# Will this change to a Trainium2 kernel pass its check?

The kernel runs 3 model parts in a row (internlm, longf, tinymoe) on the 8 cores of one Trainium2 chip. It is written with Tile and Bass and kept as a source tree under src/, which a build step joins into one file. The check builds it, runs it in the instruction-level simulator with the race detector on, and compares the outputs with a reference. The source before the change passes.

## The change

~~~diff
--- a/src/schedule.py
+++ b/src/schedule.py
@@ -1,4 +1,3 @@
-import re
 from contextlib import ExitStack
 from src import score
 from src.common.exchange import exchange
@@ -37,11 +36,10 @@
     def connect(self, outs, sends, stream=None, spare=0):
         self.links.close()
         self.link = self.links.enter_context(exchange(self.k.tc, outs, sends, stream, spare))
-    def play(self, words):
-        for word in words.split():
-            name, numbers, mark = re.fullmatch(r"([A-Za-z])(\d*)(?:@(\d+))?", word).groups()
-            self.mark = mark and int(mark)
-            self.steps[name](*map(int, numbers))
+    def play(self, steps):
+        for step in steps:
+            self.mark = step.after
+            self.steps[step.name](*step.numbers)
     def load(self, loads):
         self.k.stream.load(loads, self.mark)
     def begin(self):
@@ -50,17 +48,17 @@
     def internlm(self):
         k, p = self.k, self.one
         return {
-            "I": lambda: self.load(loads1.output_loads(k, p)),
-            "R": lambda i: tokens1.statistics(k, p, i, self.pool_core),
-            "F": lambda i: tokens1.flip_tokens(k, p, i),
-            "G": lambda c: tokens1.fold_gain(k, p, c),
-            "J": lambda i, q: qkv1.project(k, p, i, range(q * QUARTER, (q + 1) * QUARTER)),
-            "K": lambda i: qkv1.flip_heads(k, p, i),
-            "S": lambda i: attention1.weigh(k, p, i),
-            "T": lambda i: attention1.flip_weights(k, p, i),
-            "V": lambda i: attention1.mix_values(k, self.link, p, i),
-            "O": lambda i: output1.project_out(k, self.link, p, i),
-            "U": lambda *tiles: output1.store_output(k, self.link, p, tiles),
+            "load_w_o": lambda: self.load(loads1.output_loads(k, p)),
+            "stats": lambda i: tokens1.statistics(k, p, i, self.pool_core),
+            "flip": lambda i: tokens1.flip_tokens(k, p, i),
+            "fold": lambda c: tokens1.fold_gain(k, p, c),
+            "project": lambda i, q: qkv1.project(k, p, i, range(q * QUARTER, (q + 1) * QUARTER)),
+            "flip_heads": lambda i: qkv1.flip_heads(k, p, i),
+            "weigh": lambda i: attention1.weigh(k, p, i),
+            "flip_weights": lambda i: attention1.flip_weights(k, p, i),
+            "mix": lambda i: attention1.mix_values(k, self.link, p, i),
+            "output": lambda i: output1.project_out(k, self.link, p, i),
+            "store": lambda *tiles: output1.store_output(k, self.link, p, tiles),
         }
     def longf(self):
         k, p = self.k, self.two
@@ -95,28 +93,28 @@
             lambda: own.finish(k, self.link, p),
         )
         return {
-            "x": lambda n: k.marks.pass_by(k.nc.tensor, n),
-            "C": lambda: k.consts.late(),
-            "y": lambda n: keep_warm(k.nc, k.flips.take("warm", [P, 512], F32)[:], p.w_o[:, 0, 0:512], 2 * n),
-            "N": lambda: near.constants(k, p),
-            "g": lambda n: near.spread_norm(k, p, n),
-            "X": lambda j: tokens2.flip_tokens(k, p, self.one, j),
-            "P": lambda j: qkv2.project(k, p, j),
-            "H": lambda j: qkv2.flip_heads(k, p, j),
-            "Q": lambda n: (near_links, last_links)[n](),
-            "q": lambda: self.load(loads2.head_loads(k, p, self.pool_core)),
-            "b": lambda: self.load(loads2.bias_loads(k, p, self.core)),
-            "r": lambda: self.load(loads2.row_loads(k, p)),
-            "B": lambda: self.load(loads2.step_bias_loads(k, p)),
-            "W": lambda: loads2.load_own_rows(k, p, self.one),
-            "w": lambda j: attention2.weigh(k, p, tile(j)),
-            "t": lambda j: attention2.flip_weights(k, p, tile(j)),
-            "v": lambda j: attention2.mix_values(k, p, tile(j), p.mix[:, j * 128 : (j + 1) * 128]),
-            "a": lambda n: near_attention[n](),
-            "n": lambda n: near_steps[n](),
-            "o": lambda n: own_steps[n](),
-            "u": lambda f: own.lift(k, p, f),
-            "d": lambda s: own.lower(k, p, s),
+            "mark": lambda n: k.marks.pass_by(k.nc.tensor, n),
+            "late_consts": lambda: k.consts.late(),
+            "warm": lambda n: keep_warm(k.nc, k.flips.take("warm", [P, 512], F32)[:], p.w_o[:, 0, 0:512], 2 * n),
+            "near_consts": lambda: near.constants(k, p),
+            "spread_norm": lambda n: near.spread_norm(k, p, n),
+            "flip2": lambda j: tokens2.flip_tokens(k, p, self.one, j),
+            "project2": lambda j: qkv2.project(k, p, j),
+            "flip_heads2": lambda j: qkv2.flip_heads(k, p, j),
+            "links": lambda n: (near_links, last_links)[n](),
+            "load_heads": lambda: self.load(loads2.head_loads(k, p, self.pool_core)),
+            "load_biases": lambda: self.load(loads2.bias_loads(k, p, self.core)),
+            "load_rows": lambda: self.load(loads2.row_loads(k, p)),
+            "load_step_biases": lambda: self.load(loads2.step_bias_loads(k, p)),
+            "load_own": lambda: loads2.load_own_rows(k, p, self.one),
+            "weigh2": lambda j: attention2.weigh(k, p, tile(j)),
+            "flip_weights2": lambda j: attention2.flip_weights(k, p, tile(j)),
+            "mix2": lambda j: attention2.mix_values(k, p, tile(j), p.mix[:, j * 128 : (j + 1) * 128]),
+            "near_attend": lambda n: near_attention[n](),
+            "near": lambda n: near_steps[n](),
+            "own": lambda n: own_steps[n](),
+            "own_lift": lambda f: own.lift(k, p, f),
+            "own_lower": lambda s: own.lower(k, p, s),
         }
     def tinymoe(self):
         k, p = self.k, self.three
@@ -145,21 +143,21 @@
             lambda: self.link.collect(lambda: (own.store_output(k, self.two), output3.store(k, p))),
         )
         return {
-            "M": lambda: self.load(loads3.small_loads(k, p)),
-            "E": lambda x: self.load(loads3.lift_loads(k, p, x)),
-            "Y": lambda x: self.load(loads3.lower_loads(k, p, x)),
-            "m": lambda n: token_steps[n](),
-            "L": lift,
-            "A": gate,
-            "D": lower,
-            "e": step,
-            "Z": lambda n: last_steps[n](),
+            "load_small": lambda: self.load(loads3.small_loads(k, p)),
+            "load_lift": lambda x: self.load(loads3.lift_loads(k, p, x)),
+            "load_lower": lambda x: self.load(loads3.lower_loads(k, p, x)),
+            "tokens3": lambda n: token_steps[n](),
+            "lift": lift,
+            "gate": gate,
+            "lower": lower,
+            "expert": step,
+            "finish": lambda n: last_steps[n](),
         }
 def run(tc, ins, outs, stack):
     with tc.manual_schedule():
         s = Schedule(Program(tc, ins, outs, stack))
         s.begin()
-        for words in (score.INTERNLM, score.CROSSING, score.LONGF, score.TINYMOE):
-            s.play(words)
+        for steps in (score.INTERNLM, score.CROSSING, score.LONGF, score.TINYMOE):
+            s.play(steps)
         s.links.close()
 
--- a/src/score.py
+++ b/src/score.py
@@ -1,22 +1,83 @@
-INTERNLM = """
-R0 F0 G0 R1 I G1 b r E0 J00 J01 F1 J02 J03 R2
-q J10 J11 K0 J12 F2 S0 J13 R3
-J20 T0 J21 K1 V0 J22 F3 S1 J23 R4 C
-J30 T1 J31 K2 V1 J32 F4 S2 J33
-J40 T2 J41 K3 V2 J42 S3 J43 y3 T3
-K4 V3 O1 O2 S4 O3
-"""
-CROSSING = """
-Q0 X0 P0 H0 X1 P1 H1 N
-"""
-LONGF = """
-X2 U123 P2 H2 a0 n0 T4 a1 a2 V4 O0 g0 g1 w0
-n1 x2 E1@2 y2
-n2 n3 n4 n5 O4 w1 n6 B M g2 g3 t0 v0 W n7 Q1 E2@3 Y0@3 U40 Y1@3 y2
-"""
-TINYMOE = """
-m0 m1 X3 L00 t1 P3 L01 v1 m2 H3 L02 w2 L03 A0 E3 t2 w3 L10 v2 L11 L12 t3 L13 A1 v3 Y2 E4 o0
-D0 Y3 e2 Y4 o1 e3 o2 e4
-u0 u1 u2 d0 d1 d2 d3 d4 d5 o3 D4 Z0 o4 Z1 Z2
-"""
+from typing import NamedTuple
+class Step(NamedTuple):
+    name: str
+    numbers: tuple
+    after: int | None
+def step(name):
+    return lambda *numbers, after=None: Step(name, numbers, after)
+stats = step("stats")
+flip = step("flip")
+fold = step("fold")
+load_w_o = step("load_w_o")
+project = step("project")
+flip_heads = step("flip_heads")
+weigh = step("weigh")
+flip_weights = step("flip_weights")
+mix = step("mix")
+output = step("output")
+store = step("store")
+late_consts = step("late_consts")
+near_consts = step("near_consts")
+flip2 = step("flip2")
+project2 = step("project2")
+flip_heads2 = step("flip_heads2")
+links = step("links")
+load_own = step("load_own")
+weigh2 = step("weigh2")
+flip_weights2 = step("flip_weights2")
+mix2 = step("mix2")
+near_attend = step("near_attend")
+near = step("near")
+own = step("own")
+own_lift = step("own_lift")
+own_lower = step("own_lower")
+spread_norm = step("spread_norm")
+mark = step("mark")
+warm = step("warm")
+load_heads = step("load_heads")
+load_biases = step("load_biases")
+load_rows = step("load_rows")
+load_step_biases = step("load_step_biases")
+load_small = step("load_small")
+tokens3 = step("tokens3")
+lift = step("lift")
+gate = step("gate")
+lower = step("lower")
+expert = step("expert")
+finish = step("finish")
+load_lift = step("load_lift")
+load_lower = step("load_lower")
+INTERNLM = (
+    stats(0), flip(0), fold(0), stats(1), load_w_o(), fold(1), load_biases(), load_rows(), load_lift(0),
+    project(0, 0), project(0, 1), flip(1), project(0, 2), project(0, 3), stats(2),
+    load_heads(), project(1, 0), project(1, 1), flip_heads(0), project(1, 2), flip(2), weigh(0), project(1, 3),
+    stats(3),
+    project(2, 0), flip_weights(0), project(2, 1), flip_heads(1), mix(0), project(2, 2), flip(3), weigh(1),
+    project(2, 3), stats(4), late_consts(),
+    project(3, 0), flip_weights(1), project(3, 1), flip_heads(2), mix(1), project(3, 2), flip(4), weigh(2),
+    project(3, 3),
+    project(4, 0), flip_weights(2), project(4, 1), flip_heads(3), mix(2), project(4, 2), weigh(3), project(4, 3),
+    warm(3), flip_weights(3),
+    flip_heads(4), mix(3), output(1), output(2), weigh(4), output(3),
+)
+CROSSING = (
+    links(0), flip2(0), project2(0), flip_heads2(0), flip2(1), project2(1), flip_heads2(1), near_consts(),
+)
+LONGF = (
+    flip2(2), store(1, 2, 3), project2(2), flip_heads2(2), near_attend(0), near(0), flip_weights(4), near_attend(1),
+    near_attend(2), mix(4), output(0), spread_norm(0), spread_norm(1), weigh2(0),
+    near(1), mark(2), load_lift(1, after=2), warm(2),
+    near(2), near(3), near(4), near(5), output(4), weigh2(1), near(6), load_step_biases(), load_small(),
+    spread_norm(2), spread_norm(3), flip_weights2(0), mix2(0), load_own(), near(7), links(1), load_lift(2, after=3),
+    load_lower(0, after=3), store(4, 0), load_lower(1, after=3), warm(2),
+)
+TINYMOE = (
+    tokens3(0), tokens3(1), flip2(3), lift(0, 0), flip_weights2(1), project2(3), lift(0, 1), mix2(1), tokens3(2),
+    flip_heads2(3), lift(0, 2), weigh2(2), lift(0, 3), gate(0), load_lift(3), flip_weights2(2), weigh2(3), lift(1, 0),
+    mix2(2), lift(1, 1), lift(1, 2), flip_weights2(3), lift(1, 3), gate(1), mix2(3), load_lower(2), load_lift(4),
+    own(0),
+    lower(0), load_lower(3), expert(2), load_lower(4), own(1), expert(3), own(2), expert(4),
+    own_lift(0), own_lift(1), own_lift(2), own_lower(0), own_lower(1), own_lower(2), own_lower(3), own_lower(4),
+    own_lower(5), own(3), lower(4), finish(0), own(4), finish(1), finish(2),
+)
 
--- a/src/tinymoe/loads.py
+++ b/src/tinymoe/loads.py
@@ -1,6 +1,5 @@
 from src.common.stream import Load
 from src.common.types import P
-from src.tinymoe.config import STEPS, WIDTH
 PIECES = 2
 def small_loads(k, plan):
     yield Load(plan.gates, plan.gates[:], k.ins["tinymoe_gates"][:, :])
@@ -16,9 +15,5 @@
         yield from pieces(tile, tile[:].rearrange("p (s b) n -> p s (b n)", b=2), src)
 def lower_loads(k, plan, x):
     tile = plan.down[x]
-    src = k.ins["tinymoe_w_down"][x, :, :].rearrange("(s p) n -> p s n", p=P)
-    size = WIDTH // PIECES
-    for c in range(PIECES):
-        columns = slice(c * size, (c + 1) * size)
-        yield Load(tile, tile[:, :, columns], src[:, :, columns])
+    yield from pieces(tile, tile[:], k.ins["tinymoe_w_down"][x, :, :].rearrange("(s p) n -> p s n", p=P))
 
~~~

## Review

The change renames the score's letters to named steps and rewrites lower_loads in src/tinymoe/loads.py to use pieces. This read is to find out how pieces splits a tile and a source, and on which axis, compared with the old column halves.

~~~text
$ cat -n src/tinymoe/loads.py | sed -n '1,40p'
1	from src.common.stream import Load
2	from src.common.types import P
3	from src.tinymoe.config import STEPS, WIDTH
4	PIECES = 2
5	def small_loads(k, plan):
6	    yield Load(plan.gates, plan.gates[:], k.ins["tinymoe_gates"][:, :])
7	    yield Load(plan.gain, plan.gain[:], k.ins["tinymoe_g_m"][:].rearrange("(s p b) -> p s b", p=P, b=2), "gpsimd")
8	def pieces(tile, out, src):
9	    size = out.shape[1] // PIECES
10	    for c in range(PIECES):
11	        rows = slice(c * size, (c + 1) * size)
12	        yield Load(tile, out[:, rows, :], src[:, rows, :])
13	def lift_loads(k, plan, x):
14	    for name, tile in (("gate", plan.gate[x]), ("up", plan.up[x])):
15	        src = k.ins[f"tinymoe_w_{name}"][x, :, :].rearrange("(s p b) n -> p s (b n)", p=P, b=2)
16	        yield from pieces(tile, tile[:].rearrange("p (s b) n -> p s (b n)", b=2), src)
17	def lower_loads(k, plan, x):
18	    tile = plan.down[x]
19	    src = k.ins["tinymoe_w_down"][x, :, :].rearrange("(s p) n -> p s n", p=P)
20	    size = WIDTH // PIECES
21	    for c in range(PIECES):
22	        columns = slice(c * size, (c + 1) * size)
23	        yield Load(tile, tile[:, :, columns], src[:, :, columns])
~~~

The change replaces the word parser by Step tuples. This read is to find out what each letter in src/schedule.py calls before the change, and what mark is passed to the stream by load.

~~~text
$ cat -n src/schedule.py | sed -n '1,80p'
1	import re
2	from contextlib import ExitStack
3	from src import score
4	from src.common.exchange import exchange
5	from src.common.pe import keep_warm
6	from src.common.program import Program
7	from src.common.types import F32, P
8	from src.internlm import attention as attention1
9	from src.internlm import loads as loads1
10	from src.internlm import output as output1
11	from src.internlm import qkv as qkv1
12	from src.internlm import tokens as tokens1
13	from src.internlm.config import STEPS as STEPS1
14	from src.internlm.config import TILES as TILES1
15	from src.internlm.plan import Plan as Plan1
16	from src.longf import attention as attention2
17	from src.longf import loads as loads2
18	from src.longf import near, own
19	from src.longf import qkv as qkv2
20	from src.longf import tokens as tokens2
21	from src.longf.plan import Plan as Plan2
22	from src.tinymoe import experts as experts3
23	from src.tinymoe import loads as loads3
24	from src.tinymoe import output as output3
25	from src.tinymoe import tokens as tokens3
26	from src.tinymoe.pipeline import Pipeline
27	from src.tinymoe.plan import Plan as Plan3
28	QUARTER = STEPS1 // 4
29	LATER_SENDS = 14
30	class Schedule:
31	    def __init__(self, k):
32	        self.k, self.core, self.pool_core = k, k.nc.sync.partition_id(), k.nc.gpsimd.partition_id()
33	        self.one, self.two, self.three = Plan1(k), Plan2(k), Plan3(k)
34	        self.links = ExitStack()
35	        self.link = self.mark = None
36	        self.steps = self.internlm() | self.longf() | self.tinymoe()
37	    def connect(self, outs, sends, stream=None, spare=0):
38	        self.links.close()
39	        self.link = self.links.enter_context(exchange(self.k.tc, outs, sends, stream, spare))
40	    def play(self, words):
41	        for word in words.split():
42	            name, numbers, mark = re.fullmatch(r"([A-Za-z])(\d*)(?:@(\d+))?", word).groups()
43	            self.mark = mark and int(mark)
44	            self.steps[name](*map(int, numbers))
45	    def load(self, loads):
46	        self.k.stream.load(loads, self.mark)
47	    def begin(self):
48	        self.load(loads1.first_loads(self.k, self.one))
49	        self.connect([t[:] for t in self.one.mix_all[:-1] + self.one.y_all[1:-1]], 3 * TILES1 - 5, spare=LATER_SENDS)
50	    def internlm(self):
51	        k, p = self.k, self.one
52	        return {
53	            "I": lambda: self.load(loads1.output_loads(k, p)),
54	            "R": lambda i: tokens1.statistics(k, p, i, self.pool_core),
55	            "F": lambda i: tokens1.flip_tokens(k, p, i),
56	            "G": lambda c: tokens1.fold_gain(k, p, c),
57	            "J": lambda i, q: qkv1.project(k, p, i, range(q * QUARTER, (q + 1) * QUARTER)),
58	            "K": lambda i: qkv1.flip_heads(k, p, i),
59	            "S": lambda i: attention1.weigh(k, p, i),
60	            "T": lambda i: attention1.flip_weights(k, p, i),
61	            "V": lambda i: attention1.mix_values(k, self.link, p, i),
62	            "O": lambda i: output1.project_out(k, self.link, p, i),
63	            "U": lambda *tiles: output1.store_output(k, self.link, p, tiles),
64	        }
65	    def longf(self):
66	        k, p = self.k, self.two
67	        def near_links():
68	            last = (self.one.mix_all[-1], self.one.y_all[-1], self.one.y_all[0])
69	            self.connect([t[:] for t in (p.near_mix_all, p.near_parts, p.near_sum, *last)], 8, "near")
70	        def last_links():
71	            arrivals = (p.mix_all, p.midT_all, p.parts, self.three.parts, self.three.y_all)
72	            self.connect([t[:] for t in arrivals], 6, "last")
73	        group = attention2.near_group()
74	        tile = attention2.tile_group
75	        near_steps = (
76	            lambda: near.begin_projection(k, p, self.one),
77	            lambda: near.end_projection(k, p),
78	            lambda: near.flip_mid(k, p),
79	            lambda: near.lift(k, p),
80	            lambda: near.begin_lower(k, p),
~~~

Old lower_loads halves the last axis of down, while pieces halves axis 1. An odd length there would leave its last block unloaded. This read is to find out the sizes in src/tinymoe/config.py.

~~~text
$ cat -n src/tinymoe/config.py | sed -n '1,20p'
1	TOKENS = 96
2	WIDTH = 1536
3	SOURCE_WIDTH = 768
4	EXPERTS = 5
5	HIDDEN = 512
6	STEPS = WIDTH // 128
7	HIDDEN_STEPS = HIDDEN // 128
8	COLUMNS = WIDTH // 8
9	BANK_COLUMNS = 512
10	EPS = 1e-6
~~~

src/schedule.py line 27 imports the plan that holds down from src/tinymoe/plan.py. This read is to find out the shape of down, its offsets and lifetimes and the neighbours there.

~~~text
$ cat -n src/tinymoe/plan.py | sed -n '1,60p'
1	from src.common.arena import A, B, C, D
2	from src.common.memory import GATHERED, WORK, WORK_END, Y_ALL
3	from src.common.types import BF16, CORES, F32, P
4	from src.tinymoe.config import COLUMNS, EXPERTS, HIDDEN, HIDDEN_STEPS, SOURCE_WIDTH, STEPS, TOKENS, WIDTH
5	MATRIX = 12_288
6	PLACES = (
7	    (A, "attn1-moe", A + 2 * MATRIX, "attn1-moe"),
8	    (B, "load-moe", B + 2 * MATRIX, "load-moe"),
9	    (C + MATRIX, "ffn2-moe", C, "moe"),
10	    (A, "moe2", A + 2 * MATRIX, "moe2"),
11	    (B, "moe2", B + 2 * MATRIX, "moe2"),
12	)
13	class Plan:
14	    def __init__(self, k):
15	        a = k.arena
16	        self.gate, self.up, self.down = [], [], []
17	        for lift, lift_life, lower, lower_life in PLACES:
18	            self.gate.append(a.sbuf("gate", [P, STEPS, HIDDEN], BF16, lift, lift_life))
19	            self.up.append(a.sbuf("up", [P, STEPS, HIDDEN], BF16, lift + MATRIX, lift_life))
20	            self.down.append(a.sbuf("down", [P, HIDDEN_STEPS, WIDTH], BF16, lower, lower_life))
21	        s = k.area(Y_ALL, Y_ALL + 12_288)
22	        self.hT = s.take("hT", [P, STEPS, TOKENS], BF16, "moe-moe2")
23	        self.root = s.take("root3", [P, TOKENS], F32, "moe-moe2")
24	        self.factor = s.take("factor", [P, EXPERTS, TOKENS], F32, "moe-moe2")
25	        self.gated = s.ring("gated", [P, HIDDEN_STEPS, TOKENS], F32, 2, "moe-moe2")
26	        self.lifted = s.ring("lifted", [P, HIDDEN_STEPS, TOKENS], F32, 2, "moe-moe2")
27	        self.hidden = s.ring("hidden3", [P, HIDDEN_STEPS, TOKENS], BF16, 2, "moe-moe2")
28	        s = k.area(WORK + 13_824, WORK_END - 1760)
29	        self.mean_square = s.take("mean_square3", [TOKENS, 1], F32, "moe")
30	        self.scale = s.take("scale3", [TOKENS, 1], F32, "moe")
31	        self.high = s.take("high", [TOKENS, 1], BF16, "moe")
32	        self.low = s.take("low", [TOKENS, 1], F32, "moe")
33	        self.scales = s.take("scales", [TOKENS, 2, TOKENS], BF16, "moe")
34	        self.junk = a.sbuf("junk3", [TOKENS, SOURCE_WIDTH], BF16, D, "moe")
35	        s = k.area(Y_ALL - 256, Y_ALL)
36	        self.gain = s.take("gain3", [P, STEPS // 2, 2], BF16, "attn2-moe2")
37	        self.gates = s.take("gates", [TOKENS, EXPERTS], BF16, "attn2-moe2")
38	        s = k.area(GATHERED, GATHERED + 10_240)
39	        self.parts = s.take("parts3", [TOKENS, CORES, COLUMNS], F32, "ffn2-out")
40	        self.y_all = s.take("y3_all", [TOKENS, CORES, COLUMNS], BF16, "ffn2-out")
41	        self.total = s.take("total3", [TOKENS, COLUMNS], BF16, "ffn2-out")
42	        self.part = a.sbuf("part3", [TOKENS, WIDTH], F32, C, "moe2-out")
~~~

down has HIDDEN_STEPS in the middle, 512 // 128 = 4, so pieces makes two halves of 2 blocks. Both forms yield Load objects from src.common.stream, whose queues and waits are unseen. This read is to find out how src/common/stream.py splits loads over queues and what after marks do.

~~~text
$ cat -n src/common/stream.py | sed -n '1,80p'
1	from dataclasses import dataclass
2	from itertools import cycle, groupby
3	from typing import Any
4	@dataclass(frozen=True)
5	class Load:
6	    tile: Any
7	    out: Any
8	    src: Any
9	    queue: str = "sync"
10	class Stream:
11	    def __init__(self, tc, marks, ring=48, soft=8):
12	        self.tc, self.nc, self.marks, self.count = tc, tc.nc, marks, 0
13	        self.hard = cycle([tc.alloc_semaphore(f"stream_{n}") for n in range(ring)])
14	        self.soft = cycle([tc.alloc_semaphore(f"soft_{n}") for n in range(soft)])
15	    def load(self, loads, mark=None):
16	        for _, group in groupby(loads, key=lambda load: id(load.tile)):
17	            group = [(next(self.soft if load.queue == "gpsimd" else self.hard), load) for load in group]
18	            self.count += 1
19	            with self.tc.tile_critical(name=f"load_{self.count}", done={(sem, 16): [load.tile] for sem, load in group}):
20	                if mark is not None:
21	                    self.marks.hold(getattr(self.nc, group[0][1].queue), mark)
22	                for sem, load in group:
23	                    getattr(self.nc, load.queue).dma_start(out=load.out, in_=load.src).then_inc(sem, 16)
~~~

src/schedule.py line 22 imports src/tinymoe/experts.py. This read is to find out which engine reads down, in which order, and how far the reads span.

~~~text
$ cat -n src/tinymoe/experts.py | sed -n '1,50p'
1	from src.common.pe import chain
2	from src.common.types import ALU, F32, FN, P
3	from src.tinymoe.config import BANK_COLUMNS, EXPERTS, HIDDEN_STEPS, STEPS, TOKENS, WIDTH
4	def lift_banks(k, count=2):
5	    return [k.lifts.take("lift", [P, HIDDEN_STEPS, TOKENS], F32) for _ in range(count)]
6	def lift_matrix(k, plan, w, bank, steps):
7	    for f in steps:
8	        last = chain(k.nc, bank[:, f, :], [(w[:, s, f * P : (f + 1) * P], plan.hT[:, s, :]) for s in range(STEPS)])
9	    return last
10	def lift(k, plan, x, quarter, sums):
11	    which, half = divmod(quarter, 2)
12	    if half == 0:
13	        sums += lift_banks(k, 1)
14	    lift_matrix(k, plan, (plan.gate, plan.up)[which][x], sums[which], (2 * half, 2 * half + 1))
15	def gate(k, plan, x, sums):
16	    nc = k.nc
17	    gated, lifted, hidden = plan.gated.take(), plan.lifted.take(), plan.hidden.take()
18	    wide = [P, HIDDEN_STEPS, TOKENS]
19	    nc.vector.tensor_tensor(gated[:], sums[0][:], plan.root[:].unsqueeze(1).to_broadcast(wide), ALU.mult)
20	    nc.scalar.activation(gated[:], gated[:], FN.Silu)
21	    nc.vector.tensor_tensor(lifted[:], sums[1][:], plan.factor[:, x, :].unsqueeze(1).to_broadcast(wide), ALU.mult)
22	    nc.vector.tensor_tensor(hidden[:], gated[:], lifted[:], ALU.mult)
23	    return hidden
24	def lower(k, plan, x, hidden, sums):
25	    for f in range(HIDDEN_STEPS):
26	        for c, bank in enumerate(sums):
27	            columns = plan.down[x][:, f, c * BANK_COLUMNS : (c + 1) * BANK_COLUMNS]
28	            first, last = (x, f) == (0, 0), (x, f) == (EXPERTS - 1, HIDDEN_STEPS - 1)
29	            end = k.nc.tensor.matmul(bank[:], lhsT=hidden[:, f, :], rhs=columns, start=first, stop=last)
30	    return end
31	def output_banks(k):
32	    return [k.arena.psum("down3", [TOKENS, BANK_COLUMNS], F32, bank) for bank in (1, 6, 7)][: WIDTH // BANK_COLUMNS]
~~~

Lines 1 to 80 of src/schedule.py gave the letters of the first part. This read is to find out the letters of the other two parts and whether the renamed keys map to the same calls.

~~~text
$ cat -n src/schedule.py | sed -n '80,159p'
80	            lambda: near.begin_lower(k, p),
81	            lambda: near.lower(k, self.link, p),
82	            lambda: near.sum_parts(k, self.link, p),
83	            lambda: near.finish(k, p),
84	        )
85	        near_attention = (
86	            lambda: attention2.weigh(k, p, group),
87	            lambda: attention2.flip_weights(k, p, group),
88	            lambda: (attention2.mix_values(k, p, group, p.near_mix[:]), attention2.gather_near(self.link, p)),
89	        )
90	        own_steps = (
91	            lambda: attention2.scatter_own(self.link, p),
92	            lambda: own.project(k, p),
93	            lambda: own.gather_mid(k, self.link, p),
94	            lambda: own.scatter_parts(self.link, p),
95	            lambda: own.finish(k, self.link, p),
96	        )
97	        return {
98	            "x": lambda n: k.marks.pass_by(k.nc.tensor, n),
99	            "C": lambda: k.consts.late(),
100	            "y": lambda n: keep_warm(k.nc, k.flips.take("warm", [P, 512], F32)[:], p.w_o[:, 0, 0:512], 2 * n),
101	            "N": lambda: near.constants(k, p),
102	            "g": lambda n: near.spread_norm(k, p, n),
103	            "X": lambda j: tokens2.flip_tokens(k, p, self.one, j),
104	            "P": lambda j: qkv2.project(k, p, j),
105	            "H": lambda j: qkv2.flip_heads(k, p, j),
106	            "Q": lambda n: (near_links, last_links)[n](),
107	            "q": lambda: self.load(loads2.head_loads(k, p, self.pool_core)),
108	            "b": lambda: self.load(loads2.bias_loads(k, p, self.core)),
109	            "r": lambda: self.load(loads2.row_loads(k, p)),
110	            "B": lambda: self.load(loads2.step_bias_loads(k, p)),
111	            "W": lambda: loads2.load_own_rows(k, p, self.one),
112	            "w": lambda j: attention2.weigh(k, p, tile(j)),
113	            "t": lambda j: attention2.flip_weights(k, p, tile(j)),
114	            "v": lambda j: attention2.mix_values(k, p, tile(j), p.mix[:, j * 128 : (j + 1) * 128]),
115	            "a": lambda n: near_attention[n](),
116	            "n": lambda n: near_steps[n](),
117	            "o": lambda n: own_steps[n](),
118	            "u": lambda f: own.lift(k, p, f),
119	            "d": lambda s: own.lower(k, p, s),
120	        }
121	    def tinymoe(self):
122	        k, p = self.k, self.three
123	        rows = self.two.near_y[:]
124	        sums, hidden = {}, {}
125	        def lift(x, *quarters):
126	            for quarter in quarters or range(4):
127	                experts3.lift(k, p, x, quarter, sums.setdefault(x, []))
128	        def gate(x):
129	            hidden[x] = experts3.gate(k, p, x, sums[x])
130	        pipeline = Pipeline(k.tc)
131	        def step(x):
132	            hidden[x] = pipeline.step(k, p, x, hidden[x - 1], self.sums)
133	        def lower(x):
134	            if x == 0:
135	                self.sums = experts3.output_banks(k)
136	            experts3.lower(k, p, x, hidden[x], self.sums)
137	        token_steps = (
138	            lambda: tokens3.flip_tokens(k, p, rows),
139	            lambda: tokens3.scales(k, p, rows),
140	            lambda: tokens3.factors(k, p),
141	        )
142	        last_steps = (
143	            lambda: (output3.partial(k, p, self.sums, rows), output3.scatter(self.link, p)),
144	            lambda: output3.finish(k, self.link, p),
145	            lambda: self.link.collect(lambda: (own.store_output(k, self.two), output3.store(k, p))),
146	        )
147	        return {
148	            "M": lambda: self.load(loads3.small_loads(k, p)),
149	            "E": lambda x: self.load(loads3.lift_loads(k, p, x)),
150	            "Y": lambda x: self.load(loads3.lower_loads(k, p, x)),
151	            "m": lambda n: token_steps[n](),
152	            "L": lift,
153	            "A": gate,
154	            "D": lower,
155	            "e": step,
156	            "Z": lambda n: last_steps[n](),
157	        }
158	def run(tc, ins, outs, stack):
159	    with tc.manual_schedule():
~~~

The diff replaces every score string by tuples. This read is to find out the exact words of the old src/score.py, for comparison with the new order, arguments and marks.

~~~text
$ cat -n src/score.py | sed -n '1,30p'
1	INTERNLM = """
2	R0 F0 G0 R1 I G1 b r E0 J00 J01 F1 J02 J03 R2
3	q J10 J11 K0 J12 F2 S0 J13 R3
4	J20 T0 J21 K1 V0 J22 F3 S1 J23 R4 C
5	J30 T1 J31 K2 V1 J32 F4 S2 J33
6	J40 T2 J41 K3 V2 J42 S3 J43 y3 T3
7	K4 V3 O1 O2 S4 O3
8	"""
9	CROSSING = """
10	Q0 X0 P0 H0 X1 P1 H1 N
11	"""
12	LONGF = """
13	X2 U123 P2 H2 a0 n0 T4 a1 a2 V4 O0 g0 g1 w0
14	n1 x2 E1@2 y2
15	n2 n3 n4 n5 O4 w1 n6 B M g2 g3 t0 v0 W n7 Q1 E2@3 Y0@3 U40 Y1@3 y2
16	"""
17	TINYMOE = """
18	m0 m1 X3 L00 t1 P3 L01 v1 m2 H3 L02 w2 L03 A0 E3 t2 w3 L10 v2 L11 L12 t3 L13 A1 v3 Y2 E4 o0
19	D0 Y3 e2 Y4 o1 e3 o2 e4
20	u0 u1 u2 d0 d1 d2 d3 d4 d5 o3 D4 Z0 o4 Z1 Z2
21	"""
~~~

The words match the tuples in order, numbers and marks. Stream.load gives two done semaphores to one tile. This search is to find out in the docs how several done entries for one tile are treated and what each later reader then waits for.

~~~text
$ grep -rnE done= docs
(library or docs, not printed)
~~~

The docs grep pointed to docs/trainium-docs/programming-models/02-tile.md lines 118 to 160 on done sections, where a tile under several keys counts as finished once all are reached. This read is to find out how entry waits and byte overlap work.

~~~text
$ cat -n docs/trainium-docs/programming-models/02-tile.md | sed -n '116,172p'
(library or docs, not printed)
~~~

Line 153 of 02-tile.md says body instructions wait for earlier work on their tensors. The row halves cover different bytes than column halves. This search is to find out what the page says on partial overlap between pool tiles.

~~~text
$ grep -rnE 'overlap|offset=|share(s|d)? bytes' docs/trainium-docs/programming-models/02-tile.md
(library or docs, not printed)
~~~

The grep pointed to 02-tile.md lines 48 to 71 on offset tiles, with a wait at a tile's first write. This read is to find out whether that wait spans the whole tile, which the second half of down needs.

~~~text
$ cat -n docs/trainium-docs/programming-models/02-tile.md | sed -n '46,74p'
(library or docs, not printed)
~~~

02-tile.md line 48 states the reuse wait for the whole tile, at its first write. The question left is whether the changed kernel builds and matches the reference.

## Verdict

1. src/score.py and src/schedule.py: letters become named Step tuples. Compared word by word, old lines 2-20 and the new tuples keep order, numbers and marks (E1@2, E2@3, Y0@3, Y1@3); each new key holds the same callable as its old letter. Engine and queue order, semaphore turns and bank turns therefore stay.
2. lower_loads: down is [P, 4, 1536] (HIDDEN 512 // 128 = 4). Column halves of 768 become block halves, 4 // 2 = 2, covering blocks 0-1 and 2-3. Source and tile are cut alike, so no byte is unwritten.
3. Readers: the matmul of src/tinymoe/experts.py line 29 reads each block. Stream.load still issues two DMAs on sync with a semaphore each, both listed for the tile at 16; 02-tile.md line 147 makes the tile finished only when both are reached.
4. Reuse: down[3] and down[4] replace down[0] and down[1]. 02-tile.md lines 48 and 153 order writes behind earlier tiles on these bytes. This risk weighs most: each half now meets other earlier bytes. Tile's Rust code was not open, so it rests on the page; likely closed. The queue order is the same, so a new cycle is unlikely.

Forecast: passes.

## The check

~~~text
tile_stack_internlm_longf_tinymoe.py: 38 modules, 1323 lines
Relative error of output 0 in the simulator: 3.731e-03
Relative error of output 1 in the simulator: 7.224e-03
Relative error of output 2 in the simulator: 8.281e-03
1 passed
~~~

## What the pass rests on

The changed kernel passed, with the two halves of down each under a done semaphore of src/common/stream.py line 19. This search is to find out from the docs whether the race detector reports missing order as such or only accesses that meet in simulated time.

~~~text
$ grep -rnE '[Rr]ace detector|RaceCondition|vector clock|happens-before' docs
(library or docs, not printed)
~~~

The done rules numbered 1 to 5 on 02-tile.md were read up to line 172. This read is to find out whether later rules let a tile listed under one semaphore only cover a DMA that counts on another.

~~~text
$ cat -n docs/trainium-docs/programming-models/02-tile.md | sed -n '166,190p'
(library or docs, not printed)
~~~

02-tile.md line 168 makes each listed value the kernel's duty. The question left is whether the kernel fails once the second half of down is listed under no tile.

src/common/stream.py line 19 lists the tile under the semaphore of each of its two DMAs, so the matmuls of src/tinymoe/experts.py line 29 wait for both halves of down. The patch keeps both DMAs and both semaphores, but lists no tile for the second half of down, blocks 2 and 3. The PE then waits for the first half alone. The second DMA's write and the matmul of block 2 should stay unordered, likely first for down[0] in lower(0).

~~~diff
--- a/src/common/stream.py
+++ b/src/common/stream.py
@@ -7,6 +7,7 @@
     out: Any
     src: Any
     queue: str = "sync"
+    listed: bool = True
 class Stream:
     def __init__(self, tc, marks, ring=48, soft=8):
         self.tc, self.nc, self.marks, self.count = tc, tc.nc, marks, 0
@@ -16,7 +17,7 @@
         for _, group in groupby(loads, key=lambda load: id(load.tile)):
             group = [(next(self.soft if load.queue == "gpsimd" else self.hard), load) for load in group]
             self.count += 1
-            with self.tc.tile_critical(name=f"load_{self.count}", done={(sem, 16): [load.tile] for sem, load in group}):
+            with self.tc.tile_critical(name=f"load_{self.count}", done={(sem, 16): [load.tile] if load.listed else [] for sem, load in group}):
                 if mark is not None:
                     self.marks.hold(getattr(self.nc, group[0][1].queue), mark)
                 for sem, load in group:
--- a/src/tinymoe/loads.py
+++ b/src/tinymoe/loads.py
@@ -15,5 +15,7 @@
         yield from pieces(tile, tile[:].rearrange("p (s b) n -> p s (b n)", b=2), src)
 def lower_loads(k, plan, x):
     tile = plan.down[x]
-    yield from pieces(tile, tile[:], k.ins["tinymoe_w_down"][x, :, :].rearrange("(s p) n -> p s n", p=P))
+    first, second = pieces(tile, tile[:], k.ins["tinymoe_w_down"][x, :, :].rearrange("(s p) n -> p s n", p=P))
+    yield first
+    yield Load(second.tile, second.out, second.src, second.queue, False)
 
~~~

Data race: the build goes through, and the race detector reports a RaceCondition between the DMA write of the second half of a down tile and a PE matmul of src/tinymoe/experts.py line 29 that reads it.

~~~text
tile_stack_internlm_longf_tinymoe.py: 38 modules, 1326 lines
E   concourse.bass_interp.WorkerRaceCondition: Worker process crashed during simulation: 1 (exit code 1), 2 (exit code 1), 3 (exit code 1), 4 (exit code 1), 5 (exit code 1), 6 (exit code 1), 7 (exit code 1), 8 (exit code 1)
E   Worker 1 raised bass_rust.RaceCondition: Single-core race (core 0)
E   READ(down_78_192) without proper synchronization with prior op WRITE(down_78_192) that updates stream_39 to 16, but this READ only waited on stream_39 >= 0. The prior op is SDMA packets on HWDGE queue of SP (qSPDynamicHW) engines 0,1,2,3,4,5,6,7,8,9,10,11,12,13,14,15 (#41 on engine 0).
E   Prior Instruction I-2476 :  SP DMACopy out=[dt.bfloat16@down_78_192_set+3072:[[6144, 128], [1536, 2], [1, 1536]]] in=[dt.bfloat16@tinymoe_w_down_set+393216:[[1536, 128], [196608, 2], [1, 1536]]] queue=qSPDynamicHW mode=Copy oob_is_err=True cce_op=AluOpType.bypass single_packet=False ant_dge_precooked=True  update:S[stream_39]+=16 layer=timed_kernel
E   Current Instruction I-2962 :  PE Matmult out=[dt.float32@down3_306_2953_set:[[512, 96], [1, 512]]] in=[dt.bfloat16@down_78_192_set+3072:[[6144, 128], [1, 512]], dt.bfloat16@hidden3_285_2758_set+192:[[384, 128], [1, 96]]] start_tensor_calc=False stop_tensor_calc=False tile_size=(128, 128) tile_position=(0, 0) ldweights=False  layer=timed_kernel
E   Prior WRITE AP: PhysicalAccessPattern(ap=[[6144, 128], [1536, 2], [1, 1536]], offset=3072, dtype=dt.bfloat16, dynamic_ap_info=None, memref='down_78_192', memsetref='down_78_192_set', shape_register=None, bass_ap=None)
E   Current READ AP: PhysicalAccessPattern(ap=[[6144, 128], [1, 512]], offset=3072, dtype=dt.bfloat16, dynamic_ap_info=None, memref='down_78_192', memsetref='down_78_192_set', shape_register=None, bass_ap=None)
E   Shadow view of prior WRITE:1161
E   Shadow view of current READ:1334
E   Prior Instruction Traceback:
E     File "test_sim_stack_internlm_longf_tinymoe.py", line 1161, in test_tile_stack_internlm_longf_tinymoe
E       _rtest()
E     File "test_sim_stack_internlm_longf_tinymoe.py", line 867, in test_tile_stack_internlm_longf_tinymoe
E       _ret = tile_stack_internlm_longf_tinymoe_kernel(tc, ins, outs)
E     File "src/main.py:11, in tile_stack_internlm_longf_tinymoe_kernel
E       schedule__run(tc, ins, outs, stack)
E     File "src/schedule.py:161, in schedule__run
E       s.play(steps)
E     File "src/schedule.py:42, in play
E       self.steps[step.name](*step.numbers)
E     File "src/schedule.py:148, in <lambda>
E       "load_lower": lambda x: self.load(tinymoe_loads__lower_loads(k, p, x)),
E     File "src/schedule.py:44, in load
E       self.k.stream.load(loads, self.mark)
E     File "src/common/stream.py:24, in load
E       getattr(self.nc, load.queue).dma_start(out=load.out, in_=load.src).then_inc(sem, 16)
E   Current Instruction Traceback:
E     File "test_sim_stack_internlm_longf_tinymoe.py", line 1161, in test_tile_stack_internlm_longf_tinymoe
E       _rtest()
E     File "test_sim_stack_internlm_longf_tinymoe.py", line 867, in test_tile_stack_internlm_longf_tinymoe
E       _ret = tile_stack_internlm_longf_tinymoe_kernel(tc, ins, outs)
E     File "src/main.py:11, in tile_stack_internlm_longf_tinymoe_kernel
E       schedule__run(tc, ins, outs, stack)
E     File "src/schedule.py:161, in schedule__run
E       s.play(steps)
E     File "src/schedule.py:42, in play
E       self.steps[step.name](*step.numbers)
E     File "src/schedule.py:134, in lower
E       tinymoe_experts__lower(k, p, x, hidden[x], self.sums)
E     File "src/tinymoe/experts.py:29, in tinymoe_experts__lower
E       end = k.nc.tensor.matmul(bank[:], lhsT=hidden[:, f, :], rhs=columns, start=first, stop=last)
E   caused by RuntimeError: in instruction I-2962: OpDebugInfo(OpDebugInfoData { op_name: None, tensorizer_id: None, filename: Some("tile_stack_internlm_longf_tinymoe.py"), lineno: Some(457), bass_funcname: Some("tinymoe_experts__lower"), kernel_name: Some("test_tile_stack_internlm_longf_tinymoe:timed_kernel"), 
E   (The other workers' errors are in this exception's `raised`, and on stderr.)
1 failed
~~~

## Why

In src/common/stream.py, Stream.load gives each DMA of a group its own semaphore and lists the tile under each at 16. Both cuts of down, column halves before and block halves after, make two DMAs on the sync queue that together cover the tile. The changed kernel passed. With the second half's semaphore listing no tile, the run failed: a RaceCondition between the DMA that updates stream_39 to 16 and a PE matmul of src/tinymoe/experts.py line 29, which had waited only on stream_39 >= 0. This bears out the wait for the second half; the runs do not isolate the reuse waits on bytes of earlier tiles. In these runs, down loaded in two halves held with the tile listed under both semaphores and failed with it listed under the first alone.

Read before the verdict: src/tinymoe/loads.py:1-40, src/schedule.py:1-80, src/tinymoe/config.py:1-20, src/tinymoe/plan.py:1-60, src/common/stream.py:1-80, src/tinymoe/experts.py:1-50, src/schedule.py:80-159, src/score.py:1-30, docs/trainium-docs/programming-models/02-tile.md:116-172, docs/trainium-docs/programming-models/02-tile.md:46-74.
